# Will this change to a Trainium2 kernel pass its check?

The kernel runs 3 model parts in a row (beit, dsv2, gptneo) on the 8 cores of one Trainium2 chip. It is written with Tile and Bass and kept as a source tree under src/, which a build step joins into one file. The check builds it, runs it in the instruction-level simulator with the race detector on, and compares the outputs with a reference. The source before the change passes.

## The change

~~~diff
--- a/src/beit/ffn.py
+++ b/src/beit/ffn.py
@@ -16,7 +16,7 @@
             cols = slice((pair + i) * 128, (pair + i + 1) * 128)
             accumulate(nc, ps[:, i, :], [(sb["beit.w_up"][:, j, cols], acts[:, :, j, own]) for j in range(KT)])
         for i in (0, 1):
-            env.marks[f"beit.up{t}"] = nc.scalar.activation(hid[:, pair + i, :], ps[:, i, :], ACT.Gelu_apprx_tanh, bias=env.vec("beit.b_up", pair + i))
+            env.marks[f"beit.up{t}"] = nc.scalar.activation(hid[:, pair + i, :], ps[:, i, :], ACT.Gelu_apprx_tanh, bias=sb["beit.b_up"][:, pair + i : pair + i + 1])
 def down(env, t):
     nc, sb, hid, part = env.nc, env.sb, env.sb[f"beit.hid{t % 2}"], env.sb["beit.part"]
     for c in range(0, D, 512):
--- a/src/beit/plan.py
+++ b/src/beit/plan.py
@@ -23,6 +23,7 @@
     Buf("beit.x2T", (KT, OWN), F32, "beit.attention", "dsv2.hand"),
     Buf("beit.base_m", (KT, OWN), F32, "beit.attention", "dsv2.hand"),
     *(Buf(f"beit.h2T{g}", (KT, (b - a) * SHARE), BF, "beit.attention", "dsv2.hand") for g, (a, b) in enumerate(GROUPS)),
+    Buf("beit.b_up", (MT,), F32, "beit.attention", "dsv2.hand"),
     Buf("beit.w_up", (KT, FF), BF, "beit.qkv", "dsv2.hand"),
     *(Buf(f"beit.hid{i}", (MT, 128), BF, "beit.ffn", "dsv2.hand") for i in range(2)),
     Buf("beit.w_down", (MT, D), BF, "beit.qkv", "dsv2.hand"),
--- a/src/beit/project.py
+++ b/src/beit/project.py
@@ -1,8 +1,16 @@
-from src.beit.config import D, EPS, GROUPS, KT
+from src.beit.config import EPS, GROUPS, KT, MT
 from src.common import norms
 from src.common.banks import SMALL, TURN
 from src.common.matmul import accumulate
 from src.common.types import ALU, BF, F32, SHARE
+def fold_bias(env):
+    nc, sb = env.nc, env.sb
+    ps = env.ps.take(SMALL, (MT,))
+    b_m = env.small.tile([128, KT], BF, name="b_m")
+    nc.vector.tensor_copy(b_m[:], env.vec("beit.b_m"))
+    for m in range(MT):
+        accumulate(nc, ps[:, m : m + 1], [(sb["beit.w_up"][:, j, m * 128 : (m + 1) * 128], b_m[:, j : j + 1]) for j in range(KT)])
+    nc.vector.tensor_tensor(sb["beit.b_up"][:], ps[:], env.vec("beit.b_up"), ALU.add)
 def run(env, group):
     nc, sb, (first, last) = env.nc, env.sb, GROUPS[group]
     own, blocks = slice(first * SHARE, last * SHARE), last - first
@@ -25,7 +33,7 @@
     rounded = env.work.tile([128, KT, n], BF, name="rounded")
     nc.scalar.copy(rounded[:], x2)
     yield
-    yield from norms.columns_layer_norm(env, h2T[:], x2, rounded[:], D, EPS, spread("g_m"), spread("b_m"))
+    yield from norms.columns_layer_norm(env, h2T[:], x2, rounded[:], EPS, spread("g_m"))
     env.ex.gather(sb[f"beit.h2T_all{group}"][:], h2T[:], "R p j t -> S p R j t")
     both = env.small.tile([128, KT], F32, name="bias_scale")
     nc.vector.tensor_tensor(both[:], env.vec("beit.b_down"), env.vec("beit.ls_m"), ALU.mult)
--- a/src/common/consts.py
+++ b/src/common/consts.py
@@ -1,6 +1,6 @@
 from src.common.arena import Buf
 from src.common.types import ALU, AX, BF, F32, P
-COLS = {"eye": P, "flip": P, "turn": P, "mask": P, "ones": P, "fold": 16, "twin": P, "twin_turn": P}
+COLS = {"eye": P, "flip": P, "turn": P, "mask": P, "ones": P, "mean": P, "fold": 16, "twin": P, "twin_turn": P}
 NEVER = -(2.0**100)
 BUFS = [Buf("const.all", (sum(COLS.values()),), BF, "start", "end"), Buf("const.wide", (P + 1,), F32, "start", "neo.attention"), Buf("const.idle", (512,), BF, "start", "end")]
 class Consts:
@@ -16,6 +16,7 @@
         self.line(nc, self["flip"], 1, 1 - P)
         nc.gpsimd.memset(self["mask"], 0.0)
         nc.gpsimd.affine_select(self["mask"], self["mask"], pattern=[[-1, P]], compare_op=ALU.is_ge, fill=NEVER, base=0, channel_multiplier=1)
+        nc.gpsimd.memset(self["mean"], 2.0**-10)
         nc.gpsimd.memset(self["ones"], 1.0)
         for c in range(0, P, 32):
             nc.gpsimd.tensor_copy(self["turn"][:, c : c + 32], self["eye"][:, c ^ 32 : (c ^ 32) + 32])
--- a/src/common/norms.py
+++ b/src/common/norms.py
@@ -22,10 +22,10 @@
     nc.vector.tensor_scalar(minus[:], total[:], -1.0 / width, None, ALU.mult)
     nc.scalar.activation(junk, x, ACT.Square, bias=minus[:], accum_out=square[:])
     return mean[:], rsqrt(env, square[:], (1,), 1.0 / width, eps)[:]
-def column_sums(env, x):
+def column_means(env, x):
     _, blocks, n = x.shape
     ps = env.ps.take(SMALL, (n,))
-    accumulate(env.nc, ps[:], [(env.k["ones"], x[:, j, :]) for j in range(blocks)])
+    accumulate(env.nc, ps[:], [(env.k["mean"], x[:, j, :]) for j in range(blocks)])
     return ps[:]
 def squares(env, x):
     sq = env.small.tile([128, *x.shape[1:]], BF, name="squares")
@@ -33,17 +33,23 @@
     return sq[:]
 def load_tables(env):
     env.nc.scalar.preload_act_table_set("natural_log_exp_and_others")
-def columns_layer_norm(env, out, x, bf, count, eps, gain, bias):
+def columns_layer_norm(env, out, x, bf, eps, gain, bias=None):
     nc, (_, blocks, n) = env.nc, x.shape
-    over = lambda t: t[:].unsqueeze(1).to_broadcast([128, blocks, n])
-    mean = env.small.tile([128, n], F32, name="mean")
-    nc.vector.tensor_scalar(mean[:], column_sums(env, bf), 1.0 / count, None, ALU.mult)
+    over = lambda t: t.unsqueeze(1).to_broadcast([128, blocks, n])
+    mean, ratio = column_means(env, bf), 1024 / (128 * blocks)
+    if ratio != 1:
+        scaled = env.small.tile([128, n], F32, name="mean")
+        nc.vector.tensor_scalar(scaled[:], mean, ratio, None, ALU.mult)
+        mean = scaled[:]
     c = env.work.tile([128, blocks, n], F32, name="centered")
     nc.vector.tensor_tensor(c[:], x, over(mean), ALU.subtract)
     sq = squares(env, c[:])
+    nc.vector.tensor_tensor(c[:], c[:], gain, ALU.mult)
     yield
-    rstd = rsqrt(env, column_sums(env, sq), (n,), 1.0 / count, eps)
-    nc.vector.tensor_tensor(c[:], c[:], over(rstd), ALU.mult)
-    nc.vector.tensor_tensor(c[:], c[:], gain, ALU.mult)
-    nc.vector.tensor_tensor(out, c[:], bias, ALU.add)
+    rstd = rsqrt(env, column_means(env, sq), (n,), ratio, eps)
+    if bias is None:
+        nc.vector.tensor_tensor(out, c[:], over(rstd[:]), ALU.mult)
+    else:
+        nc.vector.tensor_tensor(c[:], c[:], over(rstd[:]), ALU.mult)
+        nc.vector.tensor_tensor(out, c[:], bias, ALU.add)
 
--- a/src/dsv2/hand.py
+++ b/src/dsv2/hand.py
@@ -2,7 +2,7 @@
 from src.common.banks import SMALL, TURN
 from src.common.matmul import accumulate
 from src.common.types import ALU, BF, F32
-from src.dsv2.config import EPS, HALF, KH, KL, LORA, OWN, ROPE
+from src.dsv2.config import EPS, KH, KL, LORA, OWN, ROPE
 KEY, NORM = KL, KL + 1
 BLOCKS = KL + 3
 def run(env):
@@ -22,23 +22,22 @@
         product(ps[:, m, :], slice(m * 128, (m + 1) * 128))
     product(ps[:ROPE, KEY, :], slice(LORA, LORA + ROPE))
     v = env.small.tile([128, 2, OWN], F32, name="both_v")
-    nc.vector.tensor_scalar(v[:, 0], norms.column_sums(env, squares), 1.0 / HALF, EPS, ALU.mult, ALU.add)
+    nc.vector.tensor_scalar(v[:, 0], norms.column_means(env, squares), EPS, 0.5, ALU.add, ALU.mult)
     squares = norms.squares(env, ps[:, :KL])
     key = env.small.tile([128, OWN], BF, name="key")
     nc.vector.tensor_copy(key[:ROPE], ps[:ROPE, KEY, :])
+    lat = env.work.tile([128, KL, OWN], F32, name="lat")
+    nc.vector.tensor_tensor(lat[:], ps[:, :KL], env.vec.spread("dsv2.g_c", OWN), ALU.mult)
     yield
-    mean = env.small.tile([128, OWN], F32, name="mean_lat")
-    nc.vector.tensor_scalar(mean[:], norms.column_sums(env, squares), 1.0 / LORA, None, ALU.mult)
-    nc.vector.scalar_tensor_tensor(v[:, 1], v[:, 0], EPS, mean[:], ALU.mult, ALU.add)
-    r = norms.rsqrt(env, v[:], (2, OWN))
-    lat = env.work.tile([128, KL, OWN], F32, name="lat")
-    nc.vector.tensor_tensor(lat[:], ps[:, :KL], over(r[:, 1], KL), ALU.mult)
-    nc.vector.tensor_tensor(out[:, :KL], lat[:], env.vec.spread("dsv2.g_c", OWN), ALU.mult)
-    turn_key(env, out[:, KEY], key, r[:, 0])
+    turned = turn_key(env, key)
+    nc.vector.scalar_tensor_tensor(v[:, 1], v[:, 0], EPS, norms.column_means(env, squares), ALU.mult, ALU.add)
+    r = norms.rsqrt(env, v[:], (2, OWN), 2.0)
+    nc.vector.tensor_tensor(out[:, :KL], lat[:], over(r[:, 1], KL), ALU.mult)
+    nc.vector.tensor_tensor(out[:, KEY], turned, r[:, 0], ALU.mult)
     nc.vector.tensor_copy(out[:, NORM], r[:, 0])
     nc.vector.tensor_tensor(out[:, NORM + 1], r[:, 0], out[:, NORM], ALU.subtract)
     env.ex.gather(sb["dsv2.latT"][:], out[:], "R p j t -> S p R j t")
-def turn_key(env, out, key, r):
+def turn_key(env, key):
     nc = env.nc
     ps = env.ps.take(SMALL, (2, OWN))
     turn = env.small.tile([128, 2, OWN], F32, name="turn")
@@ -46,5 +45,5 @@
         nc.tensor.matmul(ps[:, i, :], lhsT=env.k[table][:ROPE], rhs=key[:ROPE], start=True, stop=True)
         nc.vector.tensor_tensor(turn[:, i], ps[:, i], env.sb[f"dsv2.{angles}_ownT"][:], ALU.mult)
     nc.vector.tensor_tensor(turn[:, 0], turn[:, 0], turn[:, 1], ALU.add)
-    nc.vector.tensor_tensor(out, turn[:, 0], r, ALU.mult)
+    return turn[:, 0]
 
--- a/src/dsv2/project.py
+++ b/src/dsv2/project.py
@@ -19,10 +19,10 @@
     y = sb["beit.yT0"][:, :, a * SHARE : (a + 1) * SHARE].unsqueeze(1).to_broadcast([128, 2, KH, SHARE])
     nc.vector.tensor_tensor(halves(x2), halves(ps[:]), y, ALU.add)
     squares = norms.squares(env, x2)
+    nc.vector.tensor_tensor(h[:], x2, env.vec.spread("dsv2.g_m", SHARE), ALU.mult)
     yield
-    r = norms.rsqrt(env, norms.column_sums(env, squares), (SHARE,), 1.0 / D, EPS)
-    nc.vector.tensor_tensor(h[:], x2, r[:].unsqueeze(1).to_broadcast([128, KT, SHARE]), ALU.mult)
-    nc.vector.tensor_tensor(sb["dsv2.h2T"][:, a], h[:], env.vec.spread("dsv2.g_m", SHARE), ALU.mult)
+    r = norms.rsqrt(env, norms.column_means(env, squares), (SHARE,), 1024 / D, EPS)
+    nc.vector.tensor_tensor(sb["dsv2.h2T"][:, a], h[:], r[:].unsqueeze(1).to_broadcast([128, KT, SHARE]), ALU.mult)
     env.ex.gather(sb["dsv2.h2T_all"][:, a], sb["dsv2.h2T"][:, a], "R p j t -> S p R j t")
     if a == TT - 1:
         rounded = env.work.tile([128, KT, SHARE], BF, name="rounded")
--- a/src/gptneo/norm.py
+++ b/src/gptneo/norm.py
@@ -1,11 +1,11 @@
 from src.common import norms, reduce
 from src.common.types import ALU
-from src.gptneo.config import B, D, EPS, KT
+from src.gptneo.config import B, EPS, KT
 def run(env):
     nc, sb, x = env.nc, env.sb, env.sb["neo.xT"]
     env.vec.turn("neo")
     ps = reduce.columns(env, sb["neo.x_parts"], KT)
     nc.vector.tensor_tensor(x[:], ps[:], sb["neo.res"][:, 7], ALU.add)
     yield
-    yield from norms.columns_layer_norm(env, sb["neo.hT"][:], x[:], x[:], D, EPS, env.vec.spread("neo.g_a", B), env.vec.spread("neo.b_a", B))
+    yield from norms.columns_layer_norm(env, sb["neo.hT"][:], x[:], x[:], EPS, env.vec.spread("neo.g_a", B), env.vec.spread("neo.b_a", B))
 
--- a/src/schedule.py
+++ b/src/schedule.py
@@ -44,7 +44,8 @@
         beit_qkv.values(env)
         pipeline(attention)
         beit_norm.own(env)
-        warm.spin(env, 12)
+        beit_project.fold_bias(env)
+        warm.spin(env, 20)
         run_all(beit_project.run(env, 0), beit_project.run(env, 1))
         env.tc.no_sync_barrier()
         env.phase("beit.ffn")
~~~

## Review

The change adds a buffer beit.b_up in the plan, a PSUM take and matmuls in fold_bias, a mean constant column, reordered norms and a longer warm spin. Which files does src hold?

~~~text
$ wc -l src/*
    1 src/NAME
   30 src/beit/attention.py
   25 src/beit/config.py
   26 src/beit/ffn.py
   25 src/beit/finish.py
   26 src/beit/norm.py
   55 src/beit/plan.py
   32 src/beit/project.py
   24 src/beit/qkv.py
  206 src/build.py
   56 src/common/arena.py
   14 src/common/banks.py
   35 src/common/consts.py
   15 src/common/env.py
   17 src/common/evac.py
   25 src/common/exchange.py
    4 src/common/matmul.py
   48 src/common/norms.py
   24 src/common/order.py
    7 src/common/reduce.py
   17 src/common/softmax.py
   55 src/common/stream.py
   12 src/common/types.py
   34 src/common/vectors.py
    6 src/common/warm.py
   27 src/dsv2/attention.py
   16 src/dsv2/config.py
   31 src/dsv2/experts.py
   18 src/dsv2/finish.py
   30 src/dsv2/fold.py
   49 src/dsv2/hand.py
   23 src/dsv2/lift.py
   74 src/dsv2/plan.py
   30 src/dsv2/project.py
   24 src/dsv2/query.py
   31 src/gptneo/attention.py
   12 src/gptneo/cache.py
   10 src/gptneo/config.py
   22 src/gptneo/finish.py
   10 src/gptneo/norm.py
   44 src/gptneo/plan.py
   11 src/gptneo/project.py
   13 src/gptneo/qkv.py
   31 src/main.py
   94 src/schedule.py
 1419 total
~~~

The listing shows 44 source files, among them src/schedule.py with 94 lines, which the change edits near beit_project. What order do the phases, barriers and the calls around fold_bias have there?

~~~text
$ cat -n src/schedule.py | sed -n '1,80p'
1	from src.beit import attention as beit_attention
2	from src.beit import ffn as beit_ffn
3	from src.beit import finish as beit_finish
4	from src.beit import norm as beit_norm
5	from src.beit import plan as beit_plan
6	from src.beit import project as beit_project
7	from src.beit import qkv as beit_qkv
8	from src.beit.config import ORDER
9	from src.common import norms, warm
10	from src.common.order import chain, pipeline, weave
11	from src.common.order import run as run_all
12	from src.common.types import BF, ENG
13	from src.dsv2 import attention as dsv2_attention
14	from src.dsv2 import experts as dsv2_experts
15	from src.dsv2 import finish as dsv2_finish
16	from src.dsv2 import fold as dsv2_fold
17	from src.dsv2 import hand as dsv2_hand
18	from src.dsv2 import lift as dsv2_lift
19	from src.dsv2 import plan as dsv2_plan
20	from src.dsv2 import project as dsv2_project
21	from src.dsv2 import query as dsv2_query
22	from src.gptneo import attention as neo_attention
23	from src.gptneo import cache as neo_cache
24	from src.gptneo import finish as neo_finish
25	from src.gptneo import norm as neo_norm
26	from src.gptneo import plan as neo_plan
27	from src.gptneo import project as neo_project
28	from src.gptneo import qkv as neo_qkv
29	PHASES = [
30	    "start", "beit.qkv", "beit.attention", "beit.ffn", "dsv2.hand", "dsv2.attention", "dsv2.norm",
31	    "dsv2.experts", "neo.cache", "neo.attention", "end",
32	]
33	def first_half(env):
34	    env.phase("start")
35	    norms.load_tables(env)
36	    warm.spin(env, 34)
37	    env.load_own([*beit_plan.own_loads(env), *dsv2_plan.own_loads(env)])
38	    env.phase("beit.qkv")
39	    with env.ex.open("beit", [env.sb[n] for n in (*beit_plan.LANDING, *dsv2_plan.HANDED)], 18):
40	        weave(beit_norm.run(env), beit_qkv.run(env))
41	        env.phase("beit.attention")
42	        attention = [beit_attention.run(env, t) for t in ORDER]
43	        next(attention[0])
44	        beit_qkv.values(env)
45	        pipeline(attention)
46	        beit_norm.own(env)
47	        warm.spin(env, 12)
48	        run_all(beit_project.run(env, 0), beit_project.run(env, 1))
49	        env.tc.no_sync_barrier()
50	        env.phase("beit.ffn")
51	        env.vec.turn("dsv2")
52	        dsv2_fold.tables(env)
53	        dsv2_fold.run(env)
54	        U = lambda t: beit_ffn.run(env, t)
55	        F = lambda t: beit_finish.run(env, t)
56	        warm.spin(env, 8)
57	        pipeline([U(1), U(2), U(3)])
58	        env.phase("dsv2.hand", env.marks["beit.up1"])
59	        weave(F(1), U(0))
60	        run_all(F(2), F(3), dsv2_hand.run(env), F(0))
61	def second_half(env):
62	    env.phase("dsv2.attention")
63	    env.landing["beit_rows"] = env.nc.dram_tensor("beit_rows", [8, 64, 1024], BF)
64	    env.landing["dsv2_rows"] = env.nc.dram_tensor("dsv2_rows", [3, 8, 16, 2048], BF)
65	    landing = [*(env.sb[n] for n in (*dsv2_plan.LANDING, *neo_plan.LANDING)), *env.landing.values()]
66	    with env.ex.open("dsv2", landing, 16):
67	        block = lambda a: chain(dsv2_attention.run(env, a), dsv2_project.run(env, a))
68	        N = lambda a: dsv2_project.norm(env, a)
69	        query, lift = dsv2_query.run(env), dsv2_lift.run(env)
70	        next(query), next(lift)
71	        run_all(lift, query)
72	        pipeline([block(0), block(1), block(2)])
73	        env.phase("dsv2.norm", env.marks["dsv2.lift"])
74	        run_all(N(0), N(1), N(2))
75	        beit_finish.output(env)
76	        env.tc.no_sync_barrier()
77	        env.phase("dsv2.experts")
78	        run_all(neo_cache.run(env))
79	        U = lambda a, *columns: dsv2_experts.up(env, a, *columns)
80	        D, F = (lambda a: dsv2_experts.down(env, a)), (lambda a: dsv2_finish.run(env, a))
~~~

Line 47 is where fold_bias would run, inside phase beit.attention, and the phase call at line 58 opens dsv2.hand before U(0) at line 59 reads beit.b_up again. How does the arena place buffers, and are the first and last phases inclusive?

~~~text
$ cat -n src/common/arena.py | sed -n '1,56p'
1	from random import Random
2	from typing import NamedTuple
3	from src.common.types import F32, P
4	ALIGN = 64
5	class Buf(NamedTuple):
6	    name: str
7	    shape: tuple
8	    dtype: object
9	    first: str
10	    last: str
11	    rows: int = P
12	    @property
13	    def bytes(self):
14	        n = 4 if self.dtype == F32 else 2
15	        for s in self.shape:
16	            n *= s
17	        return -(-n // ALIGN) * ALIGN
18	def fit(order, spans):
19	    offsets, done = {}, []
20	    for b in order:
21	        lo, hi = spans[b.name]
22	        taken = sorted((offsets[o.name], offsets[o.name] + o.bytes) for o in done if spans[o.name][0] <= hi and lo <= spans[o.name][1])
23	        spot = 0
24	        for start, end in taken:
25	            if spot + b.bytes <= start:
26	                break
27	            spot = max(spot, end)
28	        offsets[b.name] = spot
29	        done.append(b)
30	    return offsets, max(offsets[b.name] + b.bytes for b in order)
31	def place(bufs, stages, tries=60):
32	    at = {name: i for i, name in enumerate(stages)}
33	    spans = {b.name: (at[b.first], at[b.last]) for b in bufs}
34	    assert len(spans) == len(bufs), "two buffers of one name"
35	    assert all(lo <= hi for lo, hi in spans.values()), "a span that ends before it begins"
36	    life = {b.name: spans[b.name][1] - spans[b.name][0] + 1 for b in bufs}
37	    draw, best = Random(1), None
38	    for n in range(tries):
39	        blur = 0 if n < 2 else 1.5
40	        weight = {b.name: b.bytes * (life[b.name] if n else 1) * 2 ** draw.uniform(-blur, blur) for b in bufs}
41	        found = fit(sorted(bufs, key=lambda b: (-weight[b.name], b.name)), spans)
42	        if best is None or found[1] < best[1]:
43	            best = found
44	    return best
45	class Arena:
46	    def __init__(self, pool, bufs, stages):
47	        self.pool, self.bufs, self.made = pool, {b.name: b for b in bufs}, {}
48	        self.offsets, self.used = place(bufs, stages)
49	        self.at, self.now = {name: i for i, name in enumerate(stages)}, 0
50	    def __getitem__(self, name):
51	        b = self.bufs[name]
52	        assert self.at[b.first] <= self.now <= self.at[b.last], f"{name} used outside {b.first}..{b.last}"
53	        if name not in self.made:
54	            label = name.replace(".", "_")
55	            self.made[name] = self.pool.tile([b.rows, *b.shape], b.dtype, name=label, tag=label, offset=self.offsets[name])
56	        return self.made[name]
~~~

The arena treats spans as inclusive and asserts on use at line 52; the plan in the diff gives beit.w_up a life from beit.qkv to dsv2.hand. Which queue loads beit.w_up and when, per src/common/stream.py?

~~~text
$ cat -n src/common/stream.py | sed -n '1,55p'
1	from typing import NamedTuple
2	from src.common.order import after
3	RING = 64
4	PIECE = 1024
5	LIMIT, SMALL = 3 << 20, 1 << 16
6	class Load(NamedTuple):
7	    buf: str
8	    dst: object
9	    src: object
10	    queue: str = "sync"
11	class Piece(NamedTuple):
12	    buf: str
13	    dst: object
14	    src: object
15	    queue: str
16	    bytes: int
17	def cut(load, tile):
18	    dst, n = load.dst(tile), load.src.shape[-1]
19	    k = next(k for k in range(min(n, PIECE), 0, -1) if n % k == 0)
20	    size = 2 * k
21	    for s in dst.shape[:-1]:
22	        size *= s
23	    return [Piece(load.buf, dst[..., c : c + k], load.src[..., c : c + k], load.queue, size) for c in range(0, n, k)]
24	class Stream:
25	    def __init__(self, env, loads):
26	        self.env, self.waiting, self.turn = env, {}, 0
27	        self.sems = [env.tc.alloc_semaphore(f"stream{i}") for i in range(RING)]
28	        for load in loads:
29	            self.waiting.setdefault(env.sb.bufs[load.buf].first, []).append(load)
30	    def issue(self, stage, gate=None):
31	        loads = self.waiting.pop(stage, ())
32	        if not loads:
33	            return
34	        groups = {}
35	        for i, p in enumerate(p for load in loads for p in cut(load, self.env.sb[load.buf])):
36	            groups.setdefault((p.buf, i if p.bytes > SMALL else None), []).append(p)
37	        assert len(groups) <= RING, f"{stage}: {len(groups)} groups"
38	        sems = {key: self.sems[(self.turn + i) % RING] for i, key in enumerate(groups)}
39	        self.turn += len(groups)
40	        done = {(sems[key], 16 * len(pieces)): [self.env.sb[key[0]][:]] for key, pieces in groups.items()}
41	        with self.env.tc.tile_critical(name=f"stream_{stage.replace('.', '_')}", done=done) as section:
42	            self._start(groups, sems)
43	        if gate is not None:
44	            after(self.env.tc, section, gate)
45	    def _start(self, groups, sems):
46	        nc, flying = self.env.nc, []
47	        for key, pieces in groups.items():
48	            size = sum(p.bytes for p in pieces)
49	            while flying and sum(s for s, _, _ in flying) + size > LIMIT:
50	                _, sem, value = flying.pop(0)
51	                nc.sync.wait_ge(sem, value)
52	            for p in pieces:
53	                getattr(nc, p.queue).dma_start(p.dst, p.src).then_inc(sems[key], 16)
54	            if pieces[0].queue == "sync":
55	                flying.append((size, sems[key], 16 * len(pieces)))
~~~

The plan in the diff lists beit.b_up as 128 partitions of MT floats. What does src/common/env.py set for env.phase and env.marks?

~~~text
$ cat -n src/common/env.py | sed -n '1,15p'
1	import concourse.bass as bass
2	class Env:
3	    def __init__(self, tc, ins, outs):
4	        self.tc, self.nc, self.ins, self.outs = tc, tc.nc, ins, outs
5	        self.sb = self.ps = self.ex = self.k = self.vec = self.small = self.work = self.evac = self.stream = None
6	        self.landing, self.marks = {}, {}
7	    def phase(self, name, gate=None):
8	        self.sb.now = self.sb.at[name]
9	        self.stream.issue(name, gate)
10	    def load_own(self, items):
11	        core = self.nc.sync.partition_id()
12	        for buf, blocks, ap in items:
13	            rows = self.sb[buf].shape[0] // blocks
14	            for a in range(blocks):
15	                self.nc.sync.dma_start(self.sb[buf][a * rows : (a + 1) * rows], ap[bass.ds(core, 1), a].squeeze(0))
~~~

The diff shows the old layer norm with the b_m bias. What does rsqrt in src/common/norms.py take and which engines do its squares and logarithms use?

~~~text
$ cat -n src/common/norms.py | sed -n '1,48p'
1	from src.common.banks import SMALL
2	from src.common.matmul import accumulate
3	from src.common.types import ACT, ALU, BF, F32
4	CHUNK = 512
5	def rsqrt(env, v, shape, scale=1.0, eps=0.0):
6	    out = env.small.tile([128, *shape], F32, name="rsqrt")
7	    env.nc.scalar.activation(out[:], v, ACT.Ln, bias=eps, scale=scale)
8	    env.nc.scalar.activation(out[:], out[:], ACT.Exp, scale=-0.5)
9	    return out
10	def rows_mean_rstd(env, x, width, eps):
11	    nc, n = env.nc, width // CHUNK
12	    both, parts = env.small.tile([128, 2], F32, name="both"), env.small.tile([128, n, 6], F32, name="parts")
13	    for c in range(n):
14	        nc.vector.bn_stats(out=parts[:, c, :], in_=x[:, c * CHUNK : (c + 1) * CHUNK])
15	    nc.vector.bn_aggr(out=both[:], in_=parts[:])
16	    return both[:, 0:1], rsqrt(env, both[:, 1:2], (1,), eps=eps)[:]
17	def rows_mean_rstd_act(env, x, junk, width, eps):
18	    nc = env.nc
19	    total, mean, minus, square = (env.small.tile([128, 1], F32, name=f"act_{n}") for n in ("total", "mean", "minus", "square"))
20	    nc.scalar.activation(junk, x, ACT.Identity, accum_out=total[:])
21	    nc.vector.tensor_scalar(mean[:], total[:], 1.0 / width, None, ALU.mult)
22	    nc.vector.tensor_scalar(minus[:], total[:], -1.0 / width, None, ALU.mult)
23	    nc.scalar.activation(junk, x, ACT.Square, bias=minus[:], accum_out=square[:])
24	    return mean[:], rsqrt(env, square[:], (1,), 1.0 / width, eps)[:]
25	def column_sums(env, x):
26	    _, blocks, n = x.shape
27	    ps = env.ps.take(SMALL, (n,))
28	    accumulate(env.nc, ps[:], [(env.k["ones"], x[:, j, :]) for j in range(blocks)])
29	    return ps[:]
30	def squares(env, x):
31	    sq = env.small.tile([128, *x.shape[1:]], BF, name="squares")
32	    env.nc.scalar.activation(sq[:], x, ACT.Square)
33	    return sq[:]
34	def load_tables(env):
35	    env.nc.scalar.preload_act_table_set("natural_log_exp_and_others")
36	def columns_layer_norm(env, out, x, bf, count, eps, gain, bias):
37	    nc, (_, blocks, n) = env.nc, x.shape
38	    over = lambda t: t[:].unsqueeze(1).to_broadcast([128, blocks, n])
39	    mean = env.small.tile([128, n], F32, name="mean")
40	    nc.vector.tensor_scalar(mean[:], column_sums(env, bf), 1.0 / count, None, ALU.mult)
41	    c = env.work.tile([128, blocks, n], F32, name="centered")
42	    nc.vector.tensor_tensor(c[:], x, over(mean), ALU.subtract)
43	    sq = squares(env, c[:])
44	    yield
45	    rstd = rsqrt(env, column_sums(env, sq), (n,), 1.0 / count, eps)
46	    nc.vector.tensor_tensor(c[:], c[:], over(rstd), ALU.mult)
47	    nc.vector.tensor_tensor(c[:], c[:], gain, ALU.mult)
48	    nc.vector.tensor_tensor(out, c[:], bias, ALU.add)
~~~

The norms change reorders the dsv2.hand steps too. Which tiles and PSUM does src/dsv2/hand.py use now, and where is the old turn_key?

~~~text
$ cat -n src/dsv2/hand.py | sed -n '1,49p'
1	from src.common import norms
2	from src.common.banks import SMALL, TURN
3	from src.common.matmul import accumulate
4	from src.common.types import ALU, BF, F32
5	from src.dsv2.config import EPS, HALF, KH, KL, LORA, OWN, ROPE
6	KEY, NORM = KL, KL + 1
7	BLOCKS = KL + 3
8	def run(env):
9	    nc, sb, w = env.nc, env.sb, env.sb["dsv2.w_kv"]
10	    y, out = sb["beit.yT0"], sb["dsv2.latT_own"]
11	    over = lambda t, n: t.unsqueeze(1).to_broadcast([128, n, OWN])
12	    env.ex.gather(sb["dsv2.hT"][:], y[:], "R p j t -> S p R j t")
13	    h = env.work.tile([128, 2, KH, OWN], BF, name="gained")
14	    for half in (0, 1):
15	        gain = env.vec("dsv2.g_a")[:, half * KH : (half + 1) * KH].unsqueeze(2).to_broadcast([128, KH, OWN])
16	        nc.vector.tensor_tensor(h[:, half], y[:], gain, ALU.mult)
17	    squares = norms.squares(env, y[:])
18	    yield
19	    ps = env.ps.take(TURN, (KL + 1, OWN))
20	    product = lambda out, cols: accumulate(nc, out, [(w[:, half, j, cols], h[:, half, j, :]) for half in (0, 1) for j in range(KH)])
21	    for m in range(KL):
22	        product(ps[:, m, :], slice(m * 128, (m + 1) * 128))
23	    product(ps[:ROPE, KEY, :], slice(LORA, LORA + ROPE))
24	    v = env.small.tile([128, 2, OWN], F32, name="both_v")
25	    nc.vector.tensor_scalar(v[:, 0], norms.column_sums(env, squares), 1.0 / HALF, EPS, ALU.mult, ALU.add)
26	    squares = norms.squares(env, ps[:, :KL])
27	    key = env.small.tile([128, OWN], BF, name="key")
28	    nc.vector.tensor_copy(key[:ROPE], ps[:ROPE, KEY, :])
29	    yield
30	    mean = env.small.tile([128, OWN], F32, name="mean_lat")
31	    nc.vector.tensor_scalar(mean[:], norms.column_sums(env, squares), 1.0 / LORA, None, ALU.mult)
32	    nc.vector.scalar_tensor_tensor(v[:, 1], v[:, 0], EPS, mean[:], ALU.mult, ALU.add)
33	    r = norms.rsqrt(env, v[:], (2, OWN))
34	    lat = env.work.tile([128, KL, OWN], F32, name="lat")
35	    nc.vector.tensor_tensor(lat[:], ps[:, :KL], over(r[:, 1], KL), ALU.mult)
36	    nc.vector.tensor_tensor(out[:, :KL], lat[:], env.vec.spread("dsv2.g_c", OWN), ALU.mult)
37	    turn_key(env, out[:, KEY], key, r[:, 0])
38	    nc.vector.tensor_copy(out[:, NORM], r[:, 0])
39	    nc.vector.tensor_tensor(out[:, NORM + 1], r[:, 0], out[:, NORM], ALU.subtract)
40	    env.ex.gather(sb["dsv2.latT"][:], out[:], "R p j t -> S p R j t")
41	def turn_key(env, out, key, r):
42	    nc = env.nc
43	    ps = env.ps.take(SMALL, (2, OWN))
44	    turn = env.small.tile([128, 2, OWN], F32, name="turn")
45	    for i, (table, angles) in enumerate((("twin", "cos"), ("twin_turn", "sin"))):
46	        nc.tensor.matmul(ps[:, i, :], lhsT=env.k[table][:ROPE], rhs=key[:ROPE], start=True, stop=True)
47	        nc.vector.tensor_tensor(turn[:, i], ps[:, i], env.sb[f"dsv2.{angles}_ownT"][:], ALU.mult)
48	    nc.vector.tensor_tensor(turn[:, 0], turn[:, 0], turn[:, 1], ALU.add)
49	    nc.vector.tensor_tensor(out, turn[:, 0], r, ALU.mult)
~~~

fold_bias takes bank class SMALL with shape (MT,). Which takes, column_sums calls, barriers and configuration numbers does the whole of src show?

~~~text
$ grep -rnE 'ps\.take|column_sums|columns_layer_norm|no_sync_barrier|^[A-Z, ]+ = [^\[]*[0-9]|HALF|GROUPS|warm\.spin' src
src/gptneo/norm.py:10:    yield from norms.columns_layer_norm(env, sb["neo.hT"][:], x[:], x[:], D, EPS, env.vec.spread("neo.g_a", B), env.vec.spread("neo.b_a", B))
src/gptneo/config.py:2:B, D, HEADS, DH, PAST = 16, 2048, 2, 128, 128
src/gptneo/config.py:3:KT = D // 128
src/gptneo/config.py:5:EPS, SCALE = 1e-5, 0.0884
src/gptneo/project.py:7:        ps = env.ps.take(WIDE, (512,), rows=B)
src/gptneo/finish.py:9:        turned = env.ps.take(TURN, (1024,), BF, B)
src/gptneo/finish.py:19:        ps = env.ps.take(WIDE, (512,), rows=B)
src/gptneo/attention.py:9:    sT = env.ps.take(SMALL, (PAIRS,))
src/gptneo/attention.py:15:    s = env.ps.take(SMALL, (PAST + 1,), rows=PAIRS)
src/gptneo/attention.py:22:    pT = env.ps.take(SMALL, (2, PAIRS))
src/gptneo/attention.py:28:    mix = env.ps.take(SMALL, (PAIRS,))
src/gptneo/cache.py:8:            ps = env.ps.take(TURN, (8, PAST), BF)
src/gptneo/qkv.py:6:    ps = env.ps.take(SMALL, (3, PAIRS))
src/schedule.py:36:    warm.spin(env, 34)
src/schedule.py:47:        warm.spin(env, 12)
src/schedule.py:49:        env.tc.no_sync_barrier()
src/schedule.py:56:        warm.spin(env, 8)
src/schedule.py:68:        N = lambda a: dsv2_project.norm(env, a)
src/schedule.py:76:        env.tc.no_sync_barrier()
src/schedule.py:79:        U = lambda a, *columns: dsv2_experts.up(env, a, *columns)
src/schedule.py:80:        D, F = (lambda a: dsv2_experts.down(env, a)), (lambda a: dsv2_finish.run(env, a))
src/common/warm.py:3:    ps = env.ps.take(SMALL, (512,))
src/common/reduce.py:4:    ps = env.ps.take(SMALL, (blocks, SHARE))
src/common/arena.py:4:ALIGN = 64
src/common/banks.py:2:BANK = 2048
src/common/banks.py:3:WIDE = (0, 1, 2)
src/common/banks.py:4:TURN = (3, 4)
src/common/banks.py:5:SMALL = (5, 6, 7)
src/common/stream.py:3:RING = 64
src/common/stream.py:4:PIECE = 1024
src/common/stream.py:5:LIMIT, SMALL = 3 << 20, 1 << 16
src/common/consts.py:3:COLS = {"eye": P, "flip": P, "turn": P, "mask": P, "ones": P, "fold": 16, "twin": P, "twin_turn": P}
src/common/consts.py:4:NEVER = -(2.0**100)
src/common/vectors.py:25:        ps = env.ps.take(TURN, (n,), BF)
src/common/types.py:2:BF = mybir.dt.bfloat16
src/common/types.py:8:P = 128
src/common/types.py:9:CORES = 8
src/common/norms.py:4:CHUNK = 512
src/common/norms.py:25:def column_sums(env, x):
src/common/norms.py:27:    ps = env.ps.take(SMALL, (n,))
(107 lines in all)
~~~

The grep printed only the first part of 107 lines: ps.take sites of gptneo and common, none of beit or dsv2, and of the three parts' configurations only gptneo's; norms.py showed Ln with scale and eps as the scale factors expect. Which lines in src/beit use h2T, w_up, b_up, b_m and what are the widths?

~~~text
$ grep -rnE 'h2T|w_up|b_up|b_m\b|^[A-Z].* = |HALF|EPS' src/beit
src/beit/norm.py:1:from src.beit.config import D, EPS, KT, OWN, T, TT
src/beit/norm.py:10:        mean, rstd = norms.rows_mean_rstd_act(env, x[:], xn[:], D, EPS) if last else norms.rows_mean_rstd(env, x, D, EPS)
src/beit/config.py:2:T, D, FF = 512, 1024, 4096 // 8
src/beit/config.py:3:HEADS, DH = 2, 64
src/beit/config.py:4:KT, TT, MT = D // 128, T // 128, FF // 128
src/beit/config.py:5:OWN = 64
src/beit/config.py:6:EPS = 1e-6
src/beit/config.py:7:SCALE = 0.125
src/beit/config.py:8:SPAN = 1023 - 127
src/beit/config.py:9:ORDER = (1, 2, 3, 0)
src/beit/config.py:10:GROUPS = ((1, 4), (0, 1))
src/beit/config.py:15:SPEC = {
src/beit/config.py:18:    "beit_w_up": (None, WAY8), "beit_b_up": (WAY8,), "beit_w_down": (WAY8, None),
src/beit/config.py:20:VECTORS = [
src/beit/config.py:23:    *((n, f"beit_{n}", KT) for n in ("b_v", "b_o", "ls_a", "g_m", "b_m", "b_down", "ls_m")),
src/beit/config.py:24:    ("b_up", "beit_b_up", MT),
src/beit/project.py:1:from src.beit.config import D, EPS, GROUPS, KT
src/beit/project.py:10:    x2, h2T = sb["beit.x2T"][:, :, own], sb[f"beit.h2T{group}"]
src/beit/project.py:28:    yield from norms.columns_layer_norm(env, h2T[:], x2, rounded[:], D, EPS, spread("g_m"), spread("b_m"))
src/beit/project.py:29:    env.ex.gather(sb[f"beit.h2T_all{group}"][:], h2T[:], "R p j t -> S p R j t")
src/beit/plan.py:6:BUFS = [
src/beit/plan.py:25:    *(Buf(f"beit.h2T{g}", (KT, (b - a) * SHARE), BF, "beit.attention", "dsv2.hand") for g, (a, b) in enumerate(GROUPS)),
src/beit/plan.py:26:    Buf("beit.w_up", (KT, FF), BF, "beit.qkv", "dsv2.hand"),
src/beit/plan.py:34:    *(Buf(f"beit.h2T_all{g}", (8, KT, (b - a) * SHARE), BF, "beit.qkv", "dsv2.hand") for g, (a, b) in enumerate(GROUPS)),
src/beit/plan.py:37:LANDING = ("beit.mix_all", "beit.h2T_all0", "beit.h2T_all1", "beit.parts")
src/beit/plan.py:47:    out.append(Load("beit.w_up", whole, blocks(ins["beit_w_up"][:, :])))
src/beit/ffn.py:12:    acts = sb[f"beit.h2T_all{group}"]
src/beit/ffn.py:17:            accumulate(nc, ps[:, i, :], [(sb["beit.w_up"][:, j, cols], acts[:, :, j, own]) for j in range(KT)])
src/beit/ffn.py:19:            env.marks[f"beit.up{t}"] = nc.scalar.activation(hid[:, pair + i, :], ps[:, i, :], ACT.Gelu_apprx_tanh, bias=env.vec("beit.b_up", pair + i))
~~~

The schedule uses run_all, weave and pipeline from src/common/order.py. In which order does run_all step the two projects and the four hand generators?

~~~text
$ cat -n src/common/order.py | sed -n '1,24p'
1	from concourse import mybir
2	SYNC, LATER = (
3	    mybir.DependencyInfo(c, mybir.DependencyReason.DATA) for c in (mybir.DependencyClass.Sync, mybir.DependencyClass.NoSync)
4	)
5	def after(tc, late, early, info=SYNC):
6	    tc.add_manual_dep(late, early.ins.name, info)
7	def run(*threads):
8	    for thread in threads:
9	        for _ in thread:
10	            pass
11	def pipeline(threads, lag=1):
12	    active, threads, step = [], list(threads), 0
13	    while active or threads:
14	        if threads and step % lag == 0:
15	            active.insert(0, threads.pop(0))
16	        active = [t for t in active if next(t, active) is not active]
17	        step += 1
18	def weave(*threads):
19	    active = list(threads)
20	    while active:
21	        active = [t for t in active if next(t, active) is not active]
22	def chain(*threads):
23	    for thread in threads:
24	        yield from thread
~~~

The dsv2 numbers were cut from the list. What are the values in src/dsv2/config.py that the new factors 0.5, 2.0 and 1024 / D rest on?

~~~text
$ grep -rnE = src/dsv2/config.py
2:T, D, HALF = 384, 2048, 1024
3:HEADS, NOPE, ROPE, DV, LORA = 2, 128, 64, 128, 512
4:QW, KVW, LIFTW = HEADS * (NOPE + ROPE), LORA + ROPE, HEADS * (NOPE + DV)
5:EXPERT, SHARED = 704, 176
6:HID = EXPERT + SHARED
7:TT, KH, KT, KL, MT = T // 128, HALF // 128, D // 128, LORA // 128, 7
8:OWN = 48
9:EPS = 1e-6
10:SCALE = 0.093819419
11:SPEC = {
16:VECTORS = [("g_a", "dsv2_g_a", 2 * KH), ("g_c", "dsv2_g_c", KL), ("g_m", "dsv2_g_m", KT)]
~~~

Schedule lines 40 and 46 call beit_norm.run and beit_norm.own. Do those lines of src/beit/norm.py write the vec tile before fold_bias reads b_m and b_up?

~~~text
$ cat -n src/beit/norm.py | sed -n '1,26p'
1	from src.beit.config import D, EPS, KT, OWN, T, TT
2	from src.common import norms
3	from src.common.banks import TURN
4	from src.common.types import ALU, BF
5	def run(env):
6	    nc, sb = env.nc, env.sb
7	    for t in range(TT):
8	        x, xn = sb[f"beit.in{t}"], sb[f"beit.xn{t}"]
9	        last = t == TT - 1
10	        mean, rstd = norms.rows_mean_rstd_act(env, x[:], xn[:], D, EPS) if last else norms.rows_mean_rstd(env, x, D, EPS)
11	        nc.vector.tensor_scalar(xn[:], x[:], mean, rstd, ALU.subtract, ALU.mult)
12	    env.vec.turn("beit")
13	    for j in range(KT):
14	        ps = env.ps.take(TURN, (T,), BF)
15	        for t in range(TT):
16	            nc.tensor.transpose(ps[:, t * 128 : (t + 1) * 128], sb[f"beit.xn{t}"][:, j * 128 : (j + 1) * 128], env.k["eye"])
17	        env.evac.affine(sb["beit.hT"][:, j, :], ps[:], env.vec("beit.g_a", j), env.vec("beit.b_a", j))
18	        yield
19	def own(env):
20	    nc, sb = env.nc, env.sb
21	    ps = env.ps.take(TURN, (KT, OWN), BF)
22	    for j in range(KT):
23	        nc.tensor.transpose(ps[:, j, :], sb["beit.x_own"][:, j * 128 : (j + 1) * 128], env.k["eye"][:OWN, :OWN])
24	    both = env.small.tile([128, KT], env.vec("beit.b_o").dtype, name="bias_scale")
25	    nc.vector.tensor_tensor(both[:], env.vec("beit.b_o"), env.vec("beit.ls_a"), ALU.mult)
26	    nc.vector.tensor_tensor(sb["beit.base_a"][:], ps[:], both[:].unsqueeze(2).to_broadcast([128, KT, OWN]), ALU.add)
~~~

beit norm.py line 12 turns the beit vectors before own at line 19, so b_m and b_up are written first. How the 60 seeded placements fall with one more buffer was not read, so SBUF fragmentation stays open with low weight. Does the changed kernel pass?

## Verdict

1. The change moves b_m out of h2T into beit.b_up = b_up + w_up^T b_m, multiplies gains earlier, turns sums into means with a 2^-10 column, and removes mean_lat.
2. Values: beit D is 1024, so ratio is 1; dsv2 D and gptneo D are 2048, so ratio is 0.5. In hand.py HALF is 1024 and LORA 512; both halves of v carry 0.5 and rsqrt scales by 2.0, which restores both. In src/beit only ffn.py line 17 reads h2T_all, and it is followed by the new bias.
3. Lifetime: beit.b_up spans beit.attention to dsv2.hand; U(0) at schedule.py line 59 is inside by arena.py line 52. norm.py line 12 turns the vectors before fold_bias reads them.
4. Stall: stream.py line 40 ties beit.w_up to its load semaphores, and schedule.py line 38 issues that load without a gate, before fold_bias. run_all is sequential (order.py lines 7 to 10), so no cycle shows in issue order.
5. Heaviest risk: memory. 256 bytes of constants join; mean_lat leaves the small pool. The shifted placement draws remain open. Likely it fits and passes.

Forecast: passes.

## The check

~~~text
tile_stack_beit_dsv2_gptneo.py: 43 modules, 1273 lines
Relative error of output 0 in the simulator: 3.436e-03
Relative error of output 1 in the simulator: 5.870e-03
Relative error of output 2 in the simulator: 6.448e-03
1 passed
~~~

## What the pass rests on

The check passed with relative errors up to 6.448e-03. fold_bias makes an earlier read of beit.w_up, so the load wait in stream.py line 40 is the candidate. Where in lib/concourse is tile_critical defined and its done argument described?

~~~text
$ grep -rnE 'def tile_critical|done:|done=' lib/concourse/tile.py
(nothing)
~~~

stream.py line 41 calls tile_critical on the context. Where in lib/concourse/tile_rust.pyi is tile_critical declared?

~~~text
$ grep -rnE 'tile_critical|done' lib/concourse/tile_rust.pyi
(library or docs, not printed)
~~~

The grep found no definition of tile_critical in tile.py, and tile_rust.pyi declares it at line 849 with done at line 854. What does that stub say about a section whose done names some but not all the tiles that its transfers write?

~~~text
$ cat -n lib/concourse/tile_rust.pyi | sed -n '845,920p'
(library or docs, not printed)
~~~

The stub at lines 849 to 855 gives the done argument a type and no rule for tiles left out of it. Do the docs state how a section treats a written tile without an entry in done?

~~~text
$ grep -rnE done= docs
(library or docs, not printed)
~~~

The docs grep pointed to programming-models/02-tile.md lines 140 to 160: a key can be listed with no tiles, and values count from the section's entry. What do those lines say about accesses to a tile which the body writes but done leaves out?

~~~text
$ cat -n docs/trainium-docs/programming-models/02-tile.md | sed -n '135,166p'
(library or docs, not printed)
~~~

02-tile.md line 160 says that an access to a tile which the body writes and done leaves out waits for all earlier work. What taking beit.w_up out of done would do in this kernel stays open. The buffer choice is the end of beit.b_up's span. What does the check do when it ends at beit.ffn?

The change's new tile beit.b_up is filled by fold_bias in beit.attention and read as the Gelu bias by up. schedule.py opens dsv2.hand at line 59 and runs U(0) at line 60, so its span must reach dsv2.hand; the arena keeps its bytes from other buffers just over that span. With the span ended at beit.ffn, the offset could go to a dsv2.hand buffer such as dsv2.latT_own, and the assertion at arena.py line 52 should refuse the build at the lookup in U(0).

~~~diff
--- a/src/beit/plan.py
+++ b/src/beit/plan.py
@@ -23,7 +23,7 @@
     Buf("beit.x2T", (KT, OWN), F32, "beit.attention", "dsv2.hand"),
     Buf("beit.base_m", (KT, OWN), F32, "beit.attention", "dsv2.hand"),
     *(Buf(f"beit.h2T{g}", (KT, (b - a) * SHARE), BF, "beit.attention", "dsv2.hand") for g, (a, b) in enumerate(GROUPS)),
-    Buf("beit.b_up", (MT,), F32, "beit.attention", "dsv2.hand"),
+    Buf("beit.b_up", (MT,), F32, "beit.attention", "beit.ffn"),
     Buf("beit.w_up", (KT, FF), BF, "beit.qkv", "dsv2.hand"),
     *(Buf(f"beit.hid{i}", (MT, 128), BF, "beit.ffn", "dsv2.hand") for i in range(2)),
     Buf("beit.w_down", (MT, D), BF, "beit.qkv", "dsv2.hand"),
~~~

Likely refused: the build should stop with an AssertionError from arena.py line 52 saying that beit.b_up is used outside beit.attention..beit.ffn, raised in up of ffn.py during U(0), before any core runs.

~~~text
tile_stack_beit_dsv2_gptneo.py: 43 modules, 1273 lines
src/main.py:31: in tile_stack_beit_dsv2_gptneo_kernel
src/schedule.py:94: in schedule__run
src/schedule.py:60: in schedule__first_half
src/common/order.py:21: in common_order__weave
src/beit/ffn.py:6: in beit_ffn__run
src/beit/ffn.py:19: in beit_ffn__up
src/common/arena.py:52: in __getitem__
E   AssertionError: beit.b_up used outside beit.attention..beit.ffn
1 failed
~~~

## Why

In the change, fold_bias in src/beit/project.py multiplies beit.w_up by b_m, adds b_up and writes beit.b_up, which up in src/beit/ffn.py reads as its Gelu bias. The span of beit.b_up in src/beit/plan.py reaches dsv2.hand, the phase in which U(0) is traced, and the check passed. With the span ended at beit.ffn, the build stopped at src/common/arena.py line 52, at the lookup in U(0). This isolates the declared span only; the runs do not isolate shared bytes, the load wait on beit.w_up, the PSUM takes or the reordered norms. In these runs, the build held where each arena buffer's span covered the phases of its lookups, and failed where beit.b_up was looked up one phase past its span.

Read before the verdict: src/schedule.py:1-80, src/common/arena.py:1-56, src/common/stream.py:1-55, src/common/env.py:1-15, src/common/norms.py:1-48, src/dsv2/hand.py:1-49, src/common/order.py:1-24, src/beit/norm.py:1-26.
